# Will this change to a Trainium2 kernel pass its check?

The kernel runs 4 model parts in a row (lintf, samvit, mingru, tinystar) on the 8 cores of one Trainium2 chip. It is written with Tile and Bass and kept as a source tree under src/, which a build step joins into one file. The check builds it, runs it in the instruction-level simulator with the race detector on, and compares the outputs with a reference. The source before the change passes.

## The change

~~~diff
--- a/src/mingru/mlp.py
+++ b/src/mingru/mlp.py
@@ -14,15 +14,15 @@
 def early(p):
     t = p.t
     chain(p, residual(p), [(t("m.order"), t("m.y1")[:, 0:512]), bias_row(p, t("m.rows"), 0, ALL, C.ROWS)], p.bank[RESIDUAL].free, part="first")
-def onto(p, n, mark, bank, free=None):
-    src, dst = p.bank[bank].ap[:, 0 : 4 * C.ROWS].rearrange("p (k r) -> p k r", k=4), p.t("m.yT")[:, n, :, :]
+def onto(p, mark, bank):
+    src, dst = p.bank[bank].ap[:, 0 : 4 * C.ROWS].rearrange("p (k r) -> p k r", k=4), p.t("m.yT")
     m = p.bank[bank].free = p.dve.after(mark).tensor_copy(dst, src)
     outs = [residual(p)[:, j * 128 : j * 128 + 128] for j in range(4)]
-    return add_rows(p, outs, dst, [m, free])
+    return add_rows(p, outs, dst, m)
 def stage(p, trail):
     t, rows = p.t, C.ROWS
     steps = [(r, t("m.gT")[:, r, :]) for r in range(8)]
-    x1 = onto(p, 0, turned_product(p, p.bank[2], t("m.wo"), steps, rows, 4, trail.there), 2)
+    x1 = onto(p, turned_product(p, p.bank[2], t("m.wo"), steps, rows, 4, trail.there), 2)
     spin(p, 1, 6)
     root = t("root")[:, 0:1]
     m = mean_square(p, residual(p), t("m.xn2"), t("root")[:, 1:2], root, C.EPS, x1)
@@ -40,7 +40,7 @@
                 view = lambda bank: bank.ap[:, 0 : 4 * rows].rearrange("p (n r) -> p n r", n=4)
                 g = p.act.after(m).activation(t("m.sg")[:, 4 * c : 4 * c + 4, :], view(p.bank[gb]), FN.Silu)
         hid.append(p.dve.after(m, g).tensor_tensor(t("m.hid")[:, 4 * c : 4 * c + 4, :], view(p.bank[ub]), t("m.sg")[:, 4 * c : 4 * c + 4, :], ALU.mult))
-    steps = [(j, t("m.hid")[:, j, :], hid[j // 4], p.stream.mark("m.down")) for j in range(12)]
-    m = onto(p, 1, turned_product(p, p.bank[0], t("m.down"), steps, rows, 4), 0, xn)
+    steps = [(t("m.hid")[:, j, :], t("m.down")[:, j, :], hid[j // 4], p.stream.mark("m.down")) for j in range(12)]
+    m = chain(p, residual(p), steps, xn, part="next")
     return p.dve.after(m).tensor_copy(t("m.y2"), residual(p))
 
--- a/src/mingru/plan.py
+++ b/src/mingru/plan.py
@@ -43,7 +43,7 @@
         ("m.sg", (128, 12, 40), F32),
         ("m.hid", (128, 12, 40), BF16),
         ("m.y2", (40, 512), BF16),
-        ("m.yT", (128, 2, 4, 40), BF16),
+        ("m.yT", (128, 4, 40), BF16),
     ]),
 ]
 
--- a/src/mingru/scan.py
+++ b/src/mingru/scan.py
@@ -5,15 +5,15 @@
 def ahead(p):
     t = p.t
     m = columns(p, t("m.cols")[:, 0:2], [(t("m.vec"), [slice(0, 128)])], 2, p.stream.mark("m.vec"), p.act)
-    p.pool.after(m).tensor_scalar(t("m.cols")[:, 2:3], t("m.cols")[:, 1:2], C.SHIFT, 0.5, ALU.add, ALU.mult)
-def stage(p, pieces):
+    return p.pool.after(m).tensor_scalar(t("m.cols")[:, 2:3], t("m.cols")[:, 1:2], C.SHIFT, 0.5, ALU.add, ALU.mult)
+def stage(p, pieces, columns_ready):
     t, cols = p.t, p.t("m.cols")
     f, u, y = (p.bank[b].ap[:, 0 : C.LENGTH] for b in (4, 5, 6))
     x = t("m.pieces").rearrange("p r (k m j) -> p k m r j", k=4, j=4)
     over = lambda w: [(w[:, k, :], x[:, k, 0:10, :, :]) for k in range(4)]
     mf, mu, my = chain(p, f, over(t("m.wf")), [pieces.there, p.stream.mark("m.wf", "m.wu", "m.wy"), [p.bank[b].free for b in (4, 5, 6)]]), chain(p, u, over(t("m.wu"))), chain(p, y, over(t("m.wy")))
     th, keep, feed, trail, side = (t("m." + n) for n in ("th", "keep", "feed", "trail", "side"))
-    a = p.act.after(mf).activation(th, f, FN.Tanh, bias=cols[:, 2:3], scale=0.5)
+    a = p.act.after(mf, columns_ready).activation(th, f, FN.Tanh, bias=cols[:, 2:3], scale=0.5)
     k = p.dve.after(a).tensor_scalar(keep, th, 0.5, 0.5, ALU.mult, ALU.add)
     b = p.pool.after(a).tensor_scalar(feed, th, -0.5, 0.5, ALU.mult, ALU.add)
     d = p.dve.after(mu, b).scalar_tensor_tensor(feed, u, cols[:, 0:1], feed, ALU.add, ALU.mult)
--- a/src/schedule.py
+++ b/src/schedule.py
@@ -32,9 +32,10 @@
     for batches in (first, second, m_own[1:], [kn], m_own[:1], [vec], m_late, t_first, [vn], t_late):
         p.stream.add(batches)
 def ahead(p):
-    m_scan.ahead(p)
+    ready = m_scan.ahead(p)
     t_query.ahead(p)
     p.dve.tensor_scalar(p.t("t.eighth"), p.t("t.rows")[0:2, :], 0.125, None, ALU.mult)
+    return ready
 def run(tc, ins, outs):
     with ExitStack() as stack, tc.manual_schedule():
         p = Program(tc, ins, outs, PLAN, stack)
@@ -70,13 +71,13 @@
             p.stream.through("m.gate", after=halves.here)
         with p.section("mingru"):
             p.act.engine.preload_act_table(FN.Silu)
-            ahead(p)
             piece = m_windows.stage(p, None)
             pieces = exchange.gather(p, "pieces", t("m.pieces"), t("m.piece").rearrange("p k r -> p (k r)"), piece)
             p.stream.through("m.up", after=pieces.here)
+            ready = ahead(p)
             t_keys.turn(p, range(0, 12), (4, 5, 6, 7), t_keys.double(p))
             warm.spin(p, 1, 7)
-            g = m_scan.stage(p, pieces)
+            g = m_scan.stage(p, pieces, ready)
             trail = exchange.scatter(p, "trail", t("m.gT"), t("m.g"), g)
             p.stream.through("m.down", after=trail.here)
             m_mlp.early(p)
~~~

## Review

The diff moves ahead(p) behind the gather, changes the tile m.yT and replaces onto by chain for the down product. This look opens src/schedule.py, the file of the last hunks: what stands in ahead, and which stages and streams surround its old and new place?

~~~text
$ cat -n src/schedule.py | sed -n '1,80p'
1	from contextlib import ExitStack
2	from src.common import consts, exchange, outputs, slots, warm
3	from src.common.isa import ALU, FN
4	from src.common.program import Program
5	from src.lintf import attend as l_attend
6	from src.lintf import loads as l_loads
7	from src.lintf import mix as l_mix
8	from src.lintf import mlp as l_mlp
9	from src.lintf import plan as l_plan
10	from src.mingru import loads as m_loads
11	from src.mingru import mlp as m_mlp
12	from src.mingru import plan as m_plan
13	from src.mingru import scan as m_scan
14	from src.mingru import windows as m_windows
15	from src.samvit import attend as s_attend
16	from src.samvit import loads as s_loads
17	from src.samvit import mlp as s_mlp
18	from src.samvit import plan as s_plan
19	from src.samvit import scores as s_scores
20	from src.tinystar import attend as t_attend
21	from src.tinystar import keys as t_keys
22	from src.tinystar import loads as t_loads
23	from src.tinystar import mlp as t_mlp
24	from src.tinystar import plan as t_plan
25	from src.tinystar import query as t_query
26	from src.tinystar import total as t_total
27	PLAN = [*consts.PLAN, *slots.PLAN, *l_plan.PLAN, *s_plan.PLAN, *m_plan.PLAN, *t_plan.PLAN]
28	def fill(p, core):
29	    first, second = s_loads.batches(p, core)
30	    m_own, m_late = m_loads.batches(p)
31	    vec, kn, vn, t_first, t_late = t_loads.batches(p, core)
32	    for batches in (first, second, m_own[1:], [kn], m_own[:1], [vec], m_late, t_first, [vn], t_late):
33	        p.stream.add(batches)
34	def ahead(p):
35	    m_scan.ahead(p)
36	    t_query.ahead(p)
37	    p.dve.tensor_scalar(p.t("t.eighth"), p.t("t.rows")[0:2, :], 0.125, None, ALU.mult)
38	def run(tc, ins, outs):
39	    with ExitStack() as stack, tc.manual_schedule():
40	        p = Program(tc, ins, outs, PLAN, stack)
41	        t, nc = p.t, p.nc
42	        p.stream.add(l_loads.batches(p))
43	        side = nc.vector.snap(nc.vector.partition_id() // 4)
44	        p.gathered = slots.gathered(p)
45	        with p.section("lintf"):
46	            p.stream.through("l.rows2")
47	            core = nc.sync.partition_id()
48	            fill(p, core)
49	            consts.make(p)
50	            nc.gpsimd.remote_dma_hostgen_rebase()
51	            k, mine = l_attend.stage(p)
52	            states = exchange.gather(p, "states", t("l.states"), t("l.mine").rearrange("p j f -> p (j f)"), mine)
53	            p.stream.through("s.rows", after=states.here)
54	            y = l_mlp.stage(p, l_mix.stage(p, k, states))
55	            warm.spin(p, 0, 10)
56	            rows = exchange.swap(p, "rows", t("l.pair")[:, 0, :], t("l.pair")[:, 1, :], y)
57	            p.stream.through("s.far", after=rows.here)
58	        with p.section("samvit"):
59	            s_attend.ahead(p)
60	            s_attend.prepare(p)
61	            qk, v = s_attend.stage(p, side)
62	            m_windows.prepare(p)
63	            mT = s_scores.stage(p, qk, v)
64	            heads = exchange.swap(p, "heads", t("s.other"), t("s.mT").rearrange("p j r -> p (j r)"), mT)
65	            p.stream.through("s.down1", after=heads.here)
66	            s_mlp.early(p, mT)
67	            part = s_mlp.stage(p, heads)
68	            exchange.to_first(p, "y0", [(p.gathered["y0"], t("l.pair")[:, 1, :])], None)
69	            halves = exchange.scatter(p, "halves", t("s.halves"), t("s.part"), part, "R (m S j) c -> S (R m j) c", m=4, j=4)
70	            p.stream.through("m.gate", after=halves.here)
71	        with p.section("mingru"):
72	            p.act.engine.preload_act_table(FN.Silu)
73	            ahead(p)
74	            piece = m_windows.stage(p, None)
75	            pieces = exchange.gather(p, "pieces", t("m.pieces"), t("m.piece").rearrange("p k r -> p (k r)"), piece)
76	            p.stream.through("m.up", after=pieces.here)
77	            t_keys.turn(p, range(0, 12), (4, 5, 6, 7), t_keys.double(p))
78	            warm.spin(p, 1, 7)
79	            g = m_scan.stage(p, pieces)
80	            trail = exchange.scatter(p, "trail", t("m.gT"), t("m.g"), g)
~~~

Line 73 ran ahead before m_windows.stage and the gather, and ahead holds m_scan.ahead, t_query.ahead and a write of t.eighth on line 37. The new place follows line 76. From the scan hunk: which engines write and read m.cols, and does any reader lack a wait?

~~~text
$ cat -n src/mingru/scan.py | sed -n '1,40p'
1	from src.common.isa import ALU, FN
2	from src.common.mm import chain
3	from src.common.vectors import columns
4	from src.mingru import config as C
5	def ahead(p):
6	    t = p.t
7	    m = columns(p, t("m.cols")[:, 0:2], [(t("m.vec"), [slice(0, 128)])], 2, p.stream.mark("m.vec"), p.act)
8	    p.pool.after(m).tensor_scalar(t("m.cols")[:, 2:3], t("m.cols")[:, 1:2], C.SHIFT, 0.5, ALU.add, ALU.mult)
9	def stage(p, pieces):
10	    t, cols = p.t, p.t("m.cols")
11	    f, u, y = (p.bank[b].ap[:, 0 : C.LENGTH] for b in (4, 5, 6))
12	    x = t("m.pieces").rearrange("p r (k m j) -> p k m r j", k=4, j=4)
13	    over = lambda w: [(w[:, k, :], x[:, k, 0:10, :, :]) for k in range(4)]
14	    mf, mu, my = chain(p, f, over(t("m.wf")), [pieces.there, p.stream.mark("m.wf", "m.wu", "m.wy"), [p.bank[b].free for b in (4, 5, 6)]]), chain(p, u, over(t("m.wu"))), chain(p, y, over(t("m.wy")))
15	    th, keep, feed, trail, side = (t("m." + n) for n in ("th", "keep", "feed", "trail", "side"))
16	    a = p.act.after(mf).activation(th, f, FN.Tanh, bias=cols[:, 2:3], scale=0.5)
17	    k = p.dve.after(a).tensor_scalar(keep, th, 0.5, 0.5, ALU.mult, ALU.add)
18	    b = p.pool.after(a).tensor_scalar(feed, th, -0.5, 0.5, ALU.mult, ALU.add)
19	    d = p.dve.after(mu, b).scalar_tensor_tensor(feed, u, cols[:, 0:1], feed, ALU.add, ALU.mult)
20	    s = p.act.after(my).activation(side, y, FN.Silu)
21	    d = p.dve.after(k, d).tensor_tensor_scan(trail, keep, feed, 0.0, ALU.mult, ALU.add)
22	    split = lambda x, first, n: x[:, first : first + 8 * n].rearrange("p (m s j) -> p s m j", s=8, j=4)
23	    for c, (dst, first, n) in enumerate(((slice(0, C.CRIT), 8 * C.REST, C.CRIT), (slice(C.CRIT, C.ROWS), 0, C.REST))):
24	        out = t("m.g")[:, :, dst].rearrange("p s (m j) -> p s m j", j=4)
25	        m = p.dve.after(d, s).tensor_tensor(out, split(trail, first, n), split(side, first, n), ALU.mult)
26	    return m
~~~

Lines 75, 76 and 80 of src/schedule.py call exchange.gather, the stream and exchange.scatter, and ahead moves past the first two. This look opens src/common/exchange.py: which engines does the gather occupy, and what do here and there stand for?

~~~text
$ cat -n src/common/exchange.py | sed -n '1,75p'
1	from concourse.libnrt import CoreAddress, get_dma_mask_from_physical, logical_to_physical_core_id
2	from concourse.replica_groups import get_cc_xor_peer_info
3	from src.common.isa import GROUP
4	from src.common.lanes import Mark
5	CORES_PER_NODE = 128
6	TO_FIRST = 4 * 16 + 4 * 8
7	class Sent:
8	    def __init__(self, here, there):
9	        self.here, self.there = here, there
10	def _semaphores(p, name):
11	    return [p.tc.alloc_semaphore(f"{name}_{end}", fresh=True) for end in ("in", "out")]
12	def _track(p, arrived, n, dst, sent, m, src):
13	    p.foreign += [(arrived, n, dst), (sent, m, src)]
14	    return Sent(Mark(sent, m), Mark(arrived, n))
15	def flat(marks):
16	    if isinstance(marks, (list, tuple)):
17	        return [m for part in marks for m in flat(part)]
18	    return [] if marks is None else [marks]
19	def _broadcast(p, name, dst, src, ready, **how):
20	    arrived, sent = _semaphores(p, name)
21	    pool, last = p.nc.gpsimd, flat(ready)
22	    p.pool.after(last[:-1])
23	    if not p.entered:
24	        how["bir_kernel_barrier"], p.entered = GROUP, True
25	    trigger = pool.remote_dma_broadcast_einops(dst, src, remote_sem=arrived, local_sem=sent, **how)
26	    if last:
27	        trigger.wait_op(last[-1].sem, last[-1].count, "sem-ge")
28	    return _track(p, arrived, trigger.ins.remote_sem_inc(), dst, sent, pool.remote_dma_broadcast_local_sem_inc, src)
29	def gather(p, name, every, mine, ready):
30	    return _broadcast(p, name, every, mine, ready, repeat="R p f -> S p R f")
31	def scatter(p, name, out, mine, ready, pattern="R p S f -> S p R f", **sizes):
32	    return _broadcast(p, name, out, mine, ready, rearrange=pattern, sizes=sizes or None)
33	def swap(p, name, theirs, mine, ready):
34	    arrived, sent = _semaphores(p, name)
35	    pool = p.nc.gpsimd
36	    for arm in pool.switch_core_id(n=CORES_PER_NODE):
37	        peer = get_cc_xor_peer_info(arm.logical, 4)
38	        pool.wait_ge(ready.sem, ready.count)
39	        pool.remote_dma(theirs, mine, remote_sem=arrived, local_sem=sent, pid=peer.peer_pid, routing_id=peer.peer_routing_id, dma_engine_mask=peer.peer_dma_mask)
40	    n = bin(peer.peer_dma_mask).count("1")
41	    return _track(p, arrived, n, theirs, sent, n, mine)
42	def to_first(p, name, pieces, ready):
43	    arrived, sent = _semaphores(p, name)
44	    pool = p.nc.gpsimd
45	    for arm in pool.switch_core_id(n=CORES_PER_NODE):
46	        rank = arm.logical % 8
47	        here, there = (logical_to_physical_core_id(k) for k in (arm.logical, arm.logical - rank))
48	        first, mask = CoreAddress.from_physical(there), get_dma_mask_from_physical(here, there)
49	        for m in flat(ready):
50	            pool.wait_ge(m.sem, m.count)
51	        for gathered, mine in pieces:
52	            pool.remote_dma(gathered[:, rank, :], mine, remote_sem=arrived, local_sem=sent, pid=first.pnc, routing_id=first.rid, dma_engine_mask=mask)
53	        own = len(pieces) * bin(mask).count("1")
54	        if rank:
55	            pool.nop().then_inc(arrived, len(pieces) * TO_FIRST)
56	        if own < len(pieces) * 16:
57	            pool.nop().then_inc(sent, len(pieces) * 16 - own)
58	    for gathered, mine in pieces:
59	        p.foreign += [(arrived, len(pieces) * TO_FIRST, gathered), (sent, len(pieces) * 16, mine)]
~~~

The Tanh on line 16 of src/mingru/scan.py reads cols column 2, written on the pool engine by line 8, and before the change waits for mf alone. The gather puts its trigger and its wait on gpsimd. From the mlp hunk: which accesses to residual, m.yT, m.down and the banks surround the replaced onto?

~~~text
$ cat -n src/mingru/mlp.py | sed -n '1,50p'
1	from src.common.isa import ALU, FN
2	from src.common.mm import bias_row, chain
3	from src.common.norm import mean_square
4	from src.common.turn import bf16, turn
5	from src.common.thin import add_rows, turned_product
6	from src.common.vectors import FOUR
7	from src.common.warm import spin
8	from src.mingru import config as C
9	ALL = slice(0, 512)
10	RESIDUAL = 7
11	RING = ((1, 2), (3, 4), (5, 6))
12	def residual(p):
13	    return p.bank[RESIDUAL].ap[: C.ROWS, :]
14	def early(p):
15	    t = p.t
16	    chain(p, residual(p), [(t("m.order"), t("m.y1")[:, 0:512]), bias_row(p, t("m.rows"), 0, ALL, C.ROWS)], p.bank[RESIDUAL].free, part="first")
17	def onto(p, n, mark, bank, free=None):
18	    src, dst = p.bank[bank].ap[:, 0 : 4 * C.ROWS].rearrange("p (k r) -> p k r", k=4), p.t("m.yT")[:, n, :, :]
19	    m = p.bank[bank].free = p.dve.after(mark).tensor_copy(dst, src)
20	    outs = [residual(p)[:, j * 128 : j * 128 + 128] for j in range(4)]
21	    return add_rows(p, outs, dst, [m, free])
22	def stage(p, trail):
23	    t, rows = p.t, C.ROWS
24	    steps = [(r, t("m.gT")[:, r, :]) for r in range(8)]
25	    x1 = onto(p, 0, turned_product(p, p.bank[2], t("m.wo"), steps, rows, 4, trail.there), 2)
26	    spin(p, 1, 6)
27	    root = t("root")[:, 0:1]
28	    m = mean_square(p, residual(p), t("m.xn2"), t("root")[:, 1:2], root, C.EPS, x1)
29	    xn = p.dve.after(m).scalar_tensor_tensor(t("m.xn2"), residual(p), root[:rows, :], t("m.gm"), ALU.mult, ALU.mult)
30	    (m,) = turn(p, t("m.xn2"), (0,), (FOUR,), xn)
31	    h2 = p.dve.after(m).tensor_copy(t("m.h2T"), bf16(p.bank[0])[:, 0 : 4 * rows].rearrange("p (k r) -> p k r", k=4))
32	    p.stream.through("t.wv", after=h2)
33	    hid = []
34	    for c, (gb, ub) in enumerate(RING):
35	        for b, w in ((gb, t("m.gate")), (ub, t("m.up"))):
36	            for n in range(4):
37	                j = 4 * c + n
38	                m = chain(p, p.bank[b].ap[:, n * rows : n * rows + rows], [(w[:, k, j * 128 : j * 128 + 128], t("m.h2T")[:, k, :]) for k in range(4)], [h2, p.stream.mark("m.gate", "m.up"), p.bank[b].free])
39	            if b == gb:
40	                view = lambda bank: bank.ap[:, 0 : 4 * rows].rearrange("p (n r) -> p n r", n=4)
41	                g = p.act.after(m).activation(t("m.sg")[:, 4 * c : 4 * c + 4, :], view(p.bank[gb]), FN.Silu)
42	        hid.append(p.dve.after(m, g).tensor_tensor(t("m.hid")[:, 4 * c : 4 * c + 4, :], view(p.bank[ub]), t("m.sg")[:, 4 * c : 4 * c + 4, :], ALU.mult))
43	    steps = [(j, t("m.hid")[:, j, :], hid[j // 4], p.stream.mark("m.down")) for j in range(12)]
44	    m = onto(p, 1, turned_product(p, p.bank[0], t("m.down"), steps, rows, 4), 0, xn)
45	    return p.dve.after(m).tensor_copy(t("m.y2"), residual(p))
~~~

The trigger waits on gpsimd for the last mark and other marks go through p.pool.after, while both new and old code call chain from src.common.mm, imported in src/mingru/scan.py line 2. What do chain and bias_row do with start, stop, part and bank waits?

~~~text
$ cat -n src/common/mm.py | sed -n '1,70p'
1	def chain(p, out, steps, ready=None, part=None):
2	    for i, (a, b, *marks) in enumerate(steps):
3	        last = i == len(steps) - 1
4	        lane = p.pe.after(ready, marks)
5	        m = (lane if last else lane.quiet).matmul(out, a, b, start=part != "next" and i == 0, stop=last, skip_group_check=part is not None)
6	    return m
7	def rows_by(xT, w, cols):
8	    return [(xT[:, k, :], w[:, k, cols]) for k in range(xT.shape[1])]
9	def cols_by(xT, w, cols):
10	    return [(w[:, k, cols], xT[:, k, :]) for k in range(xT.shape[1])]
11	def bias_row(p, stack, i, cols, rows):
12	    n = i + 1
13	    return (p.t("ident")[:n, i : i + 1].to_broadcast([n, rows]), stack[:n, cols])
14	def bias_col(p, stack, i, cols, rows):
15	    n = i + 1
16	    return (stack[:n, cols], p.t("ident")[:n, i : i + 1].to_broadcast([n, rows]))
~~~

In src/common/mm.py chain part next drops start and sets skip_group_check, and it multiplies m.hid slices by m.down slices directly. The call that runs lines 34 to 37 of src/schedule.py moves as a block and line 37 writes t.eighth. Who reads t.eighth and t.rows, and how large are the tiles?

~~~text
$ grep -rnE 't\.eighth|"t\.rows|"m\.down|"m\.vec|"m\.cols|"m\.yT|"t\.q|def (columns|add_rows|turned_product|ahead|through|mark|turn|double|spin|after|quiet)\b|\.alloc|tile_pool|"m\.up|"m\.pieces|"m\.piece"' src
src/tinystar/query.py:8:def ahead(p):
src/tinystar/query.py:18:    p.zeros = [pool.memset(t("t.qq"), 0.0), pool.memset(t("t.pr")[:, :, 1, 320:384], 0.0)]
src/tinystar/query.py:46:    q = p.dve.after(q).tensor_scalar(t("t.qT"), t("t.hf"), C.SCALE, None, ALU.mult)
src/tinystar/query.py:47:    s = chain(p, p.bank[0].ap[:, 0 : 6 * B], [(t("t.swap"), t("t.qT").rearrange("p k r -> p (k r)"))], [q, p.bank[0].free])
src/tinystar/query.py:50:    for lo, even, odd in ((0, t("t.qT"), swapped), (64, swapped, t("t.qT"))):
src/tinystar/query.py:52:            dst, part = t("t.qq")[lo : lo + 64, :, first : first + 6], src[lo : lo + 64, :, :].rearrange("p k r -> p r k")
src/tinystar/query.py:59:    k = chain(p, kb.ap[:, 0:B], cols_by(t("t.hT"), wk, slice(0, 128)) + [bias_col(p, t("t.rows"), C.ROW_K, slice(0, 128), B)], [hT, p.doubled])
src/tinystar/query.py:64:    steps = rows_by(t("t.hT"), t("t.wv"), slice(0, 64)) + [bias_row(p, t("t.rows"), C.ROW_V, slice(0, 64), B)]
src/tinystar/mlp.py:31:        steps = [(t("t.sel"), t("t.x1")[:, C.COLS[c]]), bias_row(p, t("t.eighth"), C.ROW_DOWN, C.COLS[c], C.TOTAL)] + [(t("t.hid")[:, j, :], t("t.down")[:, j, C.COLS[c]], hid[j], p.stream.mark("t.down")) for j in range(3)]
src/tinystar/plan.py:9:        ("t.rows", (4, 768), BF16),
src/tinystar/plan.py:10:        ("t.eighth", (2, 768), BF16),
src/tinystar/plan.py:34:        ("t.qT", (128, 6, 12), BF16),
src/tinystar/plan.py:35:        ("t.qq", (128, 12, 32), BF16),
src/tinystar/loads.py:30:            (t("t.rows")[0:1, :], row("b_o")),
src/tinystar/loads.py:31:            (t("t.rows")[1:2, :], row("b_down")),
src/tinystar/loads.py:32:            (t("t.rows")[2:3, 0:64], row("b_k")),
src/tinystar/loads.py:33:            (t("t.rows")[2:3, 64:128], row("b_k")),
src/tinystar/loads.py:34:            (t("t.rows")[3:4, 0:64], row("b_v")),
src/tinystar/attend.py:16:            m = (lane if last else lane.quiet).matmul(pair[out, half, 0:384], t("t.qq")[lo : lo + 64, b, :], t("t.kT")[lo : lo + 64, b, :, :].rearrange("p i n -> p (i n)"), start=True, stop=True)
src/tinystar/residual.py:12:        bias = bias_col(p, t("t.rows"), C.ROW_O, slice(j * 128, j * 128 + 128), B)
src/tinystar/keys.py:2:def turn(p, seqs, banks, ready=None):
src/tinystar/keys.py:13:def double(p):
src/samvit/attend.py:11:def ahead(p):
src/schedule.py:34:def ahead(p):
src/schedule.py:37:    p.dve.tensor_scalar(p.t("t.eighth"), p.t("t.rows")[0:2, :], 0.125, None, ALU.mult)
src/schedule.py:75:            pieces = exchange.gather(p, "pieces", t("m.pieces"), t("m.piece").rearrange("p k r -> p (k r)"), piece)
src/schedule.py:76:            p.stream.through("m.up", after=pieces.here)
src/schedule.py:81:            p.stream.through("m.down", after=trail.here)
src/common/slots.py:8:    ("m.pieces", (128, 8, 192), BF16),
src/common/turn.py:4:def turn(p, src, banks, tiles, ready):
src/common/warm.py:1:def spin(p, bank, count, after=None):
src/common/arena.py:47:            self.placed[name] = self.nc.alloc_sbuf_tensor_at(name, list(shape), dtype, offset=self.base + at)
src/common/stream.py:12:        self.ring = [program.tc.alloc_semaphore(f"load{i}") for i in range(RING)]
src/common/stream.py:19:    def through(self, name, after=None):
src/common/stream.py:51:    def mark(self, *names):
src/common/lanes.py:17:    def after(self, *marks):
src/common/vectors.py:24:def columns(p, cols, parts, bank, ready, lane):
src/common/thin.py:1:def turned_product(p, bank, w, steps, rows, tiles, ready=None, onto=False):
src/common/thin.py:10:def add_rows(p, outs, src, mark, fresh=()):
src/common/exchange.py:11:    return [p.tc.alloc_semaphore(f"{name}_{end}", fresh=True) for end in ("in", "out")]
(59 lines in all)
~~~

The last hunk of src/mingru/plan.py shrinks m.yT from two blocks of four rows of 40 to one, and whatever is placed by the plan may move. This look opens that plan: which tiles stand after m.yT, how are offsets or places given, and what shape has m.down?

~~~text
$ cat -n src/mingru/plan.py | sed -n '1,60p'
1	from src.common.arena import pack
2	from src.common.isa import BF16, F32
3	FIRST, A, G, M, T = "l_attend", "m_scan", "m_gates", "m_mlp", "t_attend"
4	PLAN = [
5	    *pack("const", 8608, (FIRST, M), [
6	        ("m.vec", (2, 128), BF16),
7	        ("m.cols", (128, 3), F32),
8	        ("m.rows", (1, 512), BF16),
9	        ("m.ga", (64, 512), BF16),
10	        ("m.gm", (40, 512), BF16),
11	        ("m.fold", (128, 64), BF16),
12	        ("m.order", (64, 40), BF16),
13	    ]),
14	    *pack("w3", 0, (FIRST, M), [
15	        ("m.wy", (128, 4, 128), BF16),
16	        ("m.wu", (128, 4, 128), BF16),
17	        ("m.wf", (128, 4, 128), BF16),
18	        ("m.wo", (128, 8, 512), BF16),
19	    ]),
20	    *pack("w1", 0, ("s_attend", M), [
21	        ("m.gate", (128, 4, 1536), BF16),
22	        ("m.up", (128, 4, 1536), BF16),
23	        ("m.down", (128, 12, 512), BF16),
24	    ]),
25	    *pack("act", 0, (A, T), [("m.y1", (64, 768), BF16)]),
26	    *pack("act", 2048, (A, M), [
27	        ("m.total", (64, 2), F32),
28	        ("m.junk", (64, 512), BF16),
29	        ("m.xn", (64, 512), BF16),
30	        ("m.piece", (128, 4, 48), BF16),
31	    ]),
32	    *pack("act", 5120, (A, M), [
33	        ("m.th", (128, 320), F32),
34	        ("m.keep", (128, 320), F32),
35	        ("m.feed", (128, 320), F32),
36	        ("m.trail", (128, 320), F32),
37	        ("m.side", (128, 320), F32),
38	        ("m.g", (128, 8, 40), BF16),
39	    ]),
40	    *pack("act", 12288, (A, T), [
41	        ("m.xn2", (40, 512), BF16),
42	        ("m.h2T", (128, 4, 40), BF16),
43	        ("m.sg", (128, 12, 40), F32),
44	        ("m.hid", (128, 12, 40), BF16),
45	        ("m.y2", (40, 512), BF16),
46	        ("m.yT", (128, 2, 4, 40), BF16),
47	    ]),
48	]
~~~

m.yT closes its pack in src/mingru/plan.py, so nothing of that pack stands after it, and m.down is twelve blocks of 512 columns. The grep placed t_query.ahead at src/tinystar/query.py line 8. Which banks, engines and waits does it use, now next to the turn and spin on lines 77 and 78 of src/schedule.py?

~~~text
$ cat -n src/tinystar/query.py | sed -n '1,45p'
1	from src.common.isa import ALU, FN
2	from src.common.mm import bias_col, bias_row, chain, cols_by, rows_by
3	from src.common.norm import centred, statistics
4	from src.common.turn import bf16
5	from src.common.vectors import JOINED, REPEATED, SIX, columns
6	from src.tinystar import config as C
7	B = C.SEQS
8	def ahead(p):
9	    t, pool = p.t, p.pool
10	    parts = [(t("t.wide"), JOINED), (t("t.wide"), SIX), (t("t.tall"), [slice(0, 128)])]
11	    columns(p, t("t.cols"), parts, 3, p.stream.mark("t.vec"), p.act)
12	    pool.tensor_copy(t("t.swap")[:, 0:64], t("ident")[:, 64:128])
13	    pool.tensor_copy(t("t.swap")[:, 64:128], t("ident")[:, 0:64])
14	    pool.after(p.stream.mark("t.vec")).tensor_copy(t("t.sel"), t("t.pick"))
15	def prepare(p):
16	    pool, t = p.pool, p.t
17	    p.act.engine.preload_act_table(FN.Exp)
18	    p.zeros = [pool.memset(t("t.qq"), 0.0), pool.memset(t("t.pr")[:, :, 1, 320:384], 0.0)]
19	def affine(p, out, src, tiles, gain, bias, mark):
20	    four = p.t("t.cols")[:, tiles : tiles + 24].rearrange("p (k v) -> p k v", v=4)
21	    column = lambda v: four[:, :, v : v + 1].to_broadcast([128, 6, B])
22	    m = p.dve.after(mark).tensor_tensor(p.t("t.hf"), src, column(gain), ALU.mult)
23	    return p.dve.after(m).tensor_tensor(out, p.t("t.hf"), column(bias), ALU.add)
24	def turned(p, xn, tiles, bank, mark):
25	    dst = bf16(p.bank[bank])[:, 0 : 6 * B]
26	    for n, s in enumerate(tiles):
27	        lane = p.pe.after(mark, p.bank[bank].free)
28	        m = (lane if n == 5 else lane.quiet).transpose(dst[:, n * B : n * B + B], xn[:, s], p.t("ident")[:B, :B])
29	    return m, dst.rearrange("p (k r) -> p k r", k=6)
30	def stage(p):
31	    t, cols = p.t, p.t("t.cols")
32	    x = t("m.y2")[:B, :]
33	    root = statistics(p, x, C.CHUNKS, t("stat"), t("mean"), t("root")[:, 0:1], C.EPS, None)
34	    xn = centred(p, t("t.xn")[:, 0:512], x, t("mean"), t("root")[:, 0:1], root)
35	    m, src = turned(p, t("t.xn")[:, 0:512], REPEATED, 0, xn)
36	    hT = affine(p, t("t.hT"), src, C.TILES_A, C.GAIN_A, C.BIAS_A, m)
37	    p.bank[0].free = hT
38	    p.doubled = p.dve.tensor_copy(t("t.wk")[:, :, 1, :], t("t.wk")[:, :, 0, :])
39	    p.stream.through("t.down", after=hT)
40	    q, qb = None, p.bank[1]
41	    for j in range(6):
42	        q = chain(p, qb.ap[:, j * B : j * B + B], cols_by(t("t.hT"), t("t.wq"), slice(j * 128, j * 128 + 128)), hT)
43	    out = qb.ap[:, 0 : 6 * B].rearrange("p (k r) -> p k r", k=6)
44	    bias = cols[:, C.BIAS_Q : C.BIAS_Q + 6].rearrange("p (k a) -> p k a", a=1).to_broadcast([128, 6, B])
45	    q = p.dve.after(q).tensor_tensor(t("t.hf"), out, bias, ALU.add)
~~~

The grep placed columns at src/common/vectors.py line 24, called on line 7 of src/mingru/scan.py with bank 2 and the act lane. Which bank accesses does it make, does it set or await the free mark, and which instruction does its returned mark stand for?

~~~text
$ cat -n src/common/vectors.py | sed -n '1,45p'
1	from src.common.isa import BF16
2	def every(step, k, start=0):
3	    return slice(start + k, start + 128 * step, step)
4	FOUR = [every(4, k) for k in range(4)]
5	SIX = [every(6, k) for k in range(6)]
6	JOINED = FOUR + [every(2, k, 512) for k in range(2)]
7	REPEATED = FOUR + [every(2, k) for k in range(2)]
8	def tiled(src, joined=False):
9	    if joined:
10	        return [src[0:512, :].rearrange("(p k) n -> p k n", k=4), src[512:768, :].rearrange("(p k) n -> p k n", k=2)]
11	    return src.rearrange("(p k) n -> p k n", p=128)
12	def pieces(tile, src, first, last, step):
13	    return [(tile[:, k : k + step, :], src[:, k : k + step, :]) for k in range(first, last, step)]
14	def wide_loads(vectors, stack):
15	    return [(stack[i : i + 1, : v.shape[0]], v.rearrange("(a n) -> a n", a=1)) for i, v in enumerate(vectors)]
16	def tall_loads(vectors, stack):
17	    loads, at = [], 0
18	    for v in vectors:
19	        n = v.shape[0] // 128
20	        loads.append((stack[at : at + n, :], v.rearrange("(a n) -> a n", n=128)))
21	        at += n
22	    assert at == stack.shape[0]
23	    return loads
24	def columns(p, cols, parts, bank, ready, lane):
25	    dst = p.bank[bank].ap.bitcast(BF16)
26	    at, todo = 0, [(stack, s) for stack, slices in parts for s in slices]
27	    for i, (stack, s) in enumerate(todo):
28	        rows = stack.shape[0]
29	        step = rows + rows % 2
30	        lane_ = p.pe.after(ready, p.ident_ready, p.bank[bank].free)
31	        m = (lane_ if i == len(todo) - 1 else lane_.quiet).transpose(dst[:, at : at + rows], stack[:, s], p.t("ident")[:rows, :rows])
32	        at += step
33	    src = dst[:, 0:at]
34	    out = lane.after(m).copy(cols[:, 0:at], src) if lane is p.act else lane.after(m).tensor_copy(cols[:, 0:at], src)
35	    p.bank[bank].free = out
36	    return out
~~~

The grep placed after at src/common/lanes.py line 17, and the Tanh wait on columns_ready depends on it. How does after turn marks into waits, does it drop marks held to be covered already, and how do counts advance on each engine?

~~~text
$ cat -n src/common/lanes.py | sed -n '1,70p'
1	EPOCH = [0]
2	class Mark:
3	    def __init__(self, sem, count):
4	        self.sem, self.count, self.epoch = sem, count, EPOCH[0]
5	class Quiet:
6	    def __init__(self, lane):
7	        self.lane = lane
8	    def __getattr__(self, op):
9	        return lambda *args, **how: self.lane.issue(op, False, args, how)
10	class Lane:
11	    def __init__(self, name, engine, sem):
12	        self.name, self.engine, self.sem = name, engine, sem
13	        self.quiet = Quiet(self)
14	        self.begin()
15	    def begin(self):
16	        self.count, self.covered, self.seen, self.touched = 0, True, {}, {}
17	    def after(self, *marks):
18	        for m in marks:
19	            if isinstance(m, (list, tuple)):
20	                self.after(*m)
21	            elif m is not None and m.epoch == EPOCH[0] and self.seen.get(id(m.sem), 0) < m.count:
22	                self.engine.wait_ge(m.sem, m.count)
23	                self.seen[id(m.sem)] = m.count
24	        return self
25	    def issue(self, op, marked, args, how):
26	        for a in (*args, *how.values()):
27	            tensor = getattr(a, "tensor", None)
28	            if tensor is not None and tensor.name not in self.touched:
29	                self.touched[tensor.name] = a
30	        inst = getattr(self.engine, op)(*args, **how)
31	        self.covered = marked
32	        if not marked:
33	            return None
34	        inst.then_inc(self.sem, 1)
35	        self.count += 1
36	        return Mark(self.sem, self.count)
37	    def __getattr__(self, op):
38	        return lambda *args, **how: self.issue(op, True, args, how)
~~~

Lane.after keeps seen counts per semaphore and waits on higher ones; columns awaits and sets bank free with the act copy as mark. The calls of p.stream.mark for m.vec and t.vec now stand after through m.up on line 76, and src/common/stream.py has a ring of load semaphores. Can later loads reuse and satisfy the counts behind such a mark?

~~~text
$ cat -n src/common/stream.py | sed -n '1,65p'
1	from src.common.isa import F32
2	from src.common.lanes import Mark
3	RING = 32
4	IN_FLIGHT = 4_000_000
5	LARGE = 60_000
6	class Batch:
7	    def __init__(self, name, loads, queue="sync"):
8	        self.name, self.loads, self.queue = name, loads, queue
9	class Stream:
10	    def __init__(self, program):
11	        self.nc = program.nc
12	        self.ring = [program.tc.alloc_semaphore(f"load{i}") for i in range(RING)]
13	        self.order, self.issued = [], 0
14	        self.begin()
15	    def begin(self):
16	        self.count, self.live, self.done, self.flying = [0] * RING, {}, [], []
17	    def add(self, batches):
18	        self.order += batches
19	    def through(self, name, after=None):
20	        self.hold(after)
21	        while True:
22	            batch = self.order.pop(0)
23	            self.issue(batch)
24	            if batch.name == name:
25	                return
26	    def hold(self, mark):
27	        if mark is not None:
28	            self.nc.sync.wait_ge(mark.sem, mark.count)
29	    def issue(self, batch):
30	        large = size_of(batch.loads[0][0]) >= LARGE
31	        groups = [[load] for load in batch.loads] if large else [batch.loads]
32	        self.live[batch.name] = [self.load(group, getattr(self.nc, batch.queue)) for group in groups]
33	    def load(self, loads, engine):
34	        slot = self.issued % RING
35	        self.issued += 1
36	        if self.count[slot]:
37	            engine.wait_ge(self.ring[slot], self.count[slot])
38	        self.count[slot] += 16 * len(loads)
39	        mark = Mark(self.ring[slot], self.count[slot])
40	        if engine is self.nc.sync:
41	            self.make_room(sum(size_of(dst) for dst, _ in loads), mark)
42	        for dst, src in loads:
43	            engine.dma_start(out=dst, in_=src).then_inc(self.ring[slot], 16)
44	        self.done += [(mark, dst) for dst, _ in loads]
45	        return mark
46	    def make_room(self, size, mark):
47	        while self.flying and sum(n for n, _ in self.flying) + size > IN_FLIGHT:
48	            _, oldest = self.flying.pop(0)
49	            self.nc.sync.wait_ge(oldest.sem, oldest.count)
50	        self.flying.append((size, mark))
51	    def mark(self, *names):
52	        return [self.live.get(n) for n in names]
53	    def finish(self, done):
54	        for mark, ap in self.done:
55	            t = ap.tensor
56	            done.setdefault((mark.sem, mark.count), []).append(t[tuple(slice(None) for _ in t.shape)])
57	def size_of(ap):
58	    n = 4 if ap.dtype == F32 else 2
59	    for k in ap.shape:
60	        n *= k
61	    return n
~~~

Within a section, Stream waits for a slot's previous count before reloading it, so a count behind an older mark is met first; no load overtakes it. Open: columns now follows m_windows.stage, line 74 of src/schedule.py. Does src/mingru/windows.py use banks 2 or 3, m.cols or t.cols, and does it set free after its last bank reader?

~~~text
$ cat -n src/mingru/windows.py | sed -n '1,60p'
1	from src.common.isa import ALU, FN
2	from src.common.mm import chain
3	from src.common.turn import bf16, turn
4	from src.common.vectors import FOUR
5	from src.mingru import config as C
6	N = C.OWN
7	def prepare(p):
8	    t, ident = p.t, p.t("ident")
9	    p.pool.tensor_tensor(t("m.fold"), ident[:, 0:64], ident[:, 64:128], ALU.add)
10	    p.pool.tensor_copy(t("m.order")[:, 0 : C.CRIT], ident[:N, C.REST : C.ROWS])
11	    p.pool.tensor_copy(t("m.order")[:, C.CRIT : C.ROWS], ident[:N, 0 : C.REST])
12	def stage(p, halves):
13	    t, fold, src = p.t, p.t("m.fold"), p.t("s.halves")
14	    low, twin, high = p.bank[0], p.bank[1], p.bank[2]
15	    a = chain(p, low.ap[:N, :], [(fold, src[:, 0:512])], [halves, low.free])
16	    b = chain(p, twin.ap[:N, :], [(fold, src[:, 0:512])], twin.free)
17	    c = chain(p, high.ap[:N, 0:256], [(fold, src[:, 512:768])], high.free)
18	    y = p.dve.after(a).tensor_copy(t("m.y1")[:, 0:512], low.ap[:N, :])
19	    total, root = t("m.total")[:, 0:1], t("m.total")[:, 1:2]
20	    s = p.act.after(b).activation(t("m.junk"), twin.ap[:N, :], FN.Square, accum_out=total)
21	    s = p.dve.after(s).tensor_scalar(root, total, 1.0 / C.WIDTH, C.EPS, ALU.mult, ALU.add)
22	    s = p.pool.after(s).tensor_tensor(root, root, t("half")[:N, :], ALU.pow)
23	    xn = p.dve.after(y, s).scalar_tensor_tensor(t("m.xn"), t("m.y1")[:, 0:512], root, t("m.ga"), ALU.mult, ALU.mult)
24	    c = p.act.after(c).copy(t("m.y1")[:, 512:768], high.ap[:N, 0:256])
25	    (m,) = turn(p, t("m.xn"), (3,), (FOUR,), xn)
26	    turned = bf16(p.bank[3])[:, 0 : 4 * N].rearrange("p (k r) -> p k r", k=4)
27	    piece = p.dve.after(m).tensor_copy(t("m.piece"), turned[:, :, 0 : C.SENT])
28	    low.free, twin.free, high.free, p.bank[3].free = y, s, c, piece
29	    return piece
~~~

Windows uses banks 2 and 3, and line 28 sets free to their last readers: the act copy c and the DVE copy piece; columns awaits both. m.cols and t.cols are not named there. Unread: src/common/thin.py, src/common/program.py, src/mingru/loads.py and the placement code, so section boundaries and load order stay partly inferred. Does the changed kernel pass?

## Verdict

1. The change runs ahead after the gather, makes Tanh wait on columns_ready, shrinks m.yT and accumulates the down product directly into residual.
2. Weightiest risk, m.cols: formerly pool wrote column 2 before the gather trigger, and pieces.there led through mf to Tanh. That order is gone. scan.py line 8 now returns the pool mark and line 16 awaits it; Lane.after really issues the wait. The DVE read of column 0 follows b, which follows Tanh. Closed.
3. Banks 2 and 3: windows.py line 28 sets free to the last readers; vectors.py line 30 awaits it. Closed.
4. Deadlock: the pool trigger awaits piece, which needs nothing from ahead; ahead awaits bank readers, not peers. No cycle appears.
5. Loads: stream.py line 37 awaits a slot's old count before reuse, so marks stay valid. Windows reads m.ga without a load mark; likely the section boundary orders it, as for s.halves with None. program.py and loads.py were not read; open, weighed as small.
6. Down product: m.hid slices (128 by 40) times m.down slices (128 by 512) fit residual; part next keeps the sums. Steps await hid, m.down and xn; hid follows h2, the last bank 0 reader, so the lost free mark is harmless. thin.py was not read, so the column order is likely equal.
7. m.yT is last in its pack, so no offset in it moves.

Forecast: passes.

## The check

~~~text
tile_stack_lintf_samvit_mingru_tinystar.py: 46 modules, 1576 lines
Relative error of output 0 in the simulator: 2.730e-03
Relative error of output 1 in the simulator: 4.127e-03
Relative error of output 2 in the simulator: 5.168e-03
Relative error of output 3 in the simulator: 6.173e-03
1 passed
~~~

## What the pass rests on

The check printed one pass with relative errors of 2.730e-03 to 6.173e-03. The safety likely rests on columns_ready in the Tanh wait. mf awaits banks 4 to 6, which t_keys.turn uses after ahead. Which engines free these banks and what does double wait on, so could a pool mark order Tanh anyway?

~~~text
$ cat -n src/tinystar/keys.py | sed -n '1,40p'
1	from src.common.turn import bf16
2	def turn(p, seqs, banks, ready=None):
3	    t = p.t
4	    for n, b in enumerate(seqs):
5	        bank = p.bank[banks[n % len(banks)]]
6	        dst = bf16(bank)[:, 0:384]
7	        for i in range(3):
8	            lane = p.pe.after(ready, bank.free)
9	            src = t("t.kn")[:, b, 2 * i : 2 * i + 2, :].rearrange("p j e -> p (j e)")
10	            m = (lane if i == 2 else lane.quiet).transpose(dst[:, i * 128 : i * 128 + 128], src, t("ident"))
11	        out = t("t.kT")[:, b, :, :].rearrange("p i n -> p (i n)")
12	        bank.free = p.dve.after(m).tensor_copy(out, dst) if n % 2 else p.act.after(m).copy(out, dst)
13	def double(p):
14	    t = p.t
15	    return p.dve.tensor_copy(t("t.kn")[64:128, :, 5, :], t("t.kn")[0:64, :, 5, :])
~~~

Lines 10 to 12 of src/tinystar/keys.py free the banks with DVE and act copies, and line 15 is a DVE copy, so those lines give no pool mark to mf. The gather trigger now stands on pool ahead of the column write. Does the kernel fail when Tanh waits for mf alone?

The wait of Tanh on columns_ready orders the pool write of column 2 of m.cols, src/mingru/scan.py line 8, before its read as bias on the act engine, line 16. Before the change the pool write stood ahead of the gather trigger and reached Tanh through pieces.there and mf. With ahead behind the gather, the lines read show no other path from that write to act: the banks are freed by DVE and act. Without the wait, the race detector should report a data race on m.cols, even if pool likely finishes first in time.

~~~diff
--- a/src/mingru/scan.py
+++ b/src/mingru/scan.py
@@ -13,7 +13,7 @@
     over = lambda w: [(w[:, k, :], x[:, k, 0:10, :, :]) for k in range(4)]
     mf, mu, my = chain(p, f, over(t("m.wf")), [pieces.there, p.stream.mark("m.wf", "m.wu", "m.wy"), [p.bank[b].free for b in (4, 5, 6)]]), chain(p, u, over(t("m.wu"))), chain(p, y, over(t("m.wy")))
     th, keep, feed, trail, side = (t("m." + n) for n in ("th", "keep", "feed", "trail", "side"))
-    a = p.act.after(mf, columns_ready).activation(th, f, FN.Tanh, bias=cols[:, 2:3], scale=0.5)
+    a = p.act.after(mf).activation(th, f, FN.Tanh, bias=cols[:, 2:3], scale=0.5)
     k = p.dve.after(a).tensor_scalar(keep, th, 0.5, 0.5, ALU.mult, ALU.add)
     b = p.pool.after(a).tensor_scalar(feed, th, -0.5, 0.5, ALU.mult, ALU.add)
     d = p.dve.after(mu, b).scalar_tensor_tensor(feed, u, cols[:, 0:1], feed, ALU.add, ALU.mult)
~~~

Data race: the build likely succeeds and the simulator's race detector should raise RaceCondition on m.cols, between the pool tensor_scalar of line 8 and the act Tanh of line 16 in src/mingru/scan.py.

~~~text
tile_stack_lintf_samvit_mingru_tinystar.py: 46 modules, 1576 lines
E   concourse.bass_interp.WorkerRaceCondition: Worker process crashed during simulation: 1 (exit code 1), 2 (exit code 1), 3 (exit code 1), 4 (exit code 1), 5 (exit code 1), 6 (exit code 1), 7 (exit code 1), 8 (exit code 1)
E   Worker 1 raised bass_rust.RaceCondition: Single-core race (core 0)
E   READ(timed_kernel/m.cols_2383) without proper synchronization with prior op WRITE(timed_kernel/m.cols_2383) which is Pool instruction #20, but this READ is only synchronized with Pool instructions through #19.
E   Prior Instruction I-2389 :  PL TensorScalarPtr wait:S[lane_act]>=65 out=[dt.float32@timed_kernel/m.cols_2383_set+2:[[3, 128], [1, 1]]] in=[dt.float32@timed_kernel/m.cols_2383_set+1:[[3, 128], [1, 1]], 1.5, 0.5] op0=AluOpType.add reverse0=False op1=AluOpType.mult reverse1=False apply_transpose=False is_tensor_scalar_addr=False is_scalar_tensor_tensor=False is_tensor_tensor_scan=False negate_second_output=False  update:S[lane_pool]++1 layer=timed_kernel
E   Current Instruction I-2515 : ACT Activation wait:S[lane_pe]>=84 out=[dt.float32@timed_kernel/m.th_2509_set:[[320, 128], [1, 320]]] in=[dt.float32@pair2_set:[[1024, 128], [1, 320]], dt.float32@timed_kernel/m.cols_2383_set+2:[[3, 128], [1, 1]], 0.5, 0] func=ActivationFunctionType.Tanh  update:S[lane_act]++1 layer=timed_kernel
E   Prior WRITE AP: PhysicalAccessPattern(ap=[[3, 128], [1, 1]], offset=2, dtype=dt.float32, dynamic_ap_info=None, memref='timed_kernel/m.cols_2383', memsetref='timed_kernel/m.cols_2383_set', shape_register=None, bass_ap=None)
E   Current READ AP: PhysicalAccessPattern(ap=[[3, 128], [1, 1]], offset=2, dtype=dt.float32, dynamic_ap_info=None, memref='timed_kernel/m.cols_2383', memsetref='timed_kernel/m.cols_2383_set', shape_register=None, bass_ap=None)
E   Shadow view of prior WRITE:834
E   Shadow view of current READ:834
E   Prior Instruction Traceback:
E     File "test_sim_stack_lintf_samvit_mingru_tinystar.py", line 1161, in test_tile_stack_lintf_samvit_mingru_tinystar
E       _rtest()
E     File "test_sim_stack_lintf_samvit_mingru_tinystar.py", line 867, in test_tile_stack_lintf_samvit_mingru_tinystar
E       _ret = tile_stack_lintf_samvit_mingru_tinystar_kernel(tc, ins, outs)
E     File "src/main.py:16, in tile_stack_lintf_samvit_mingru_tinystar_kernel
E       schedule__run(tc, ins, outs)
E     File "src/schedule.py:77, in schedule__run
E       ready = schedule__ahead(p)
E     File "src/schedule.py:35, in schedule__ahead
E       ready = mingru_scan__ahead(p)
E     File "src/mingru/scan.py:8, in mingru_scan__ahead
E       return p.pool.after(m).tensor_scalar(t("m.cols")[:, 2:3], t("m.cols")[:, 1:2], mingru_config__SHIFT, 0.5, common_isa__ALU.add, common_isa__ALU.mult)
E     File "src/common/lanes.py:38, in <lambda>
E       return lambda *args, **how: self.issue(op, True, args, how)
E     File "src/common/lanes.py:30, in issue
E       inst = getattr(self.engine, op)(*args, **how)
E   Current Instruction Traceback:
E     File "test_sim_stack_lintf_samvit_mingru_tinystar.py", line 1161, in test_tile_stack_lintf_samvit_mingru_tinystar
E       _rtest()
E     File "test_sim_stack_lintf_samvit_mingru_tinystar.py", line 867, in test_tile_stack_lintf_samvit_mingru_tinystar
E       _ret = tile_stack_lintf_samvit_mingru_tinystar_kernel(tc, ins, outs)
E     File "src/main.py:16, in tile_stack_lintf_samvit_mingru_tinystar_kernel
E       schedule__run(tc, ins, outs)
E     File "src/schedule.py:80, in schedule__run
E       g = mingru_scan__stage(p, pieces, ready)
E     File "src/mingru/scan.py:16, in mingru_scan__stage
E       a = p.act.after(mf).activation(th, f, common_isa__FN.Tanh, bias=cols[:, 2:3], scale=0.5)
E     File "src/common/lanes.py:38, in <lambda>
E       return lambda *args, **how: self.issue(op, True, args, how)
E     File "src/common/lanes.py:30, in issue
E       inst = getattr(self.engine, op)(*args, **how)
E   caused by RuntimeError: in instruction I-2515: OpDebugInfo(OpDebugInfoData { op_name: None, tensorizer_id: None, filename: Some("tile_stack_lintf_samvit_mingru_tinystar.py"), lineno: Some(94), bass_funcname: Some("common_lanes__Lane.issue"), kernel_name: Some("test_tile_stack_lintf_samvit_mingru_tinystar:timed_kernel"), 
E   (The other workers' errors are in this exception's `raised`, and on stderr.)
1 failed
~~~

## Why

In src/mingru/scan.py, Pool writes column 2 of m.cols (line 8) and the Tanh on the act engine (line 16) reads it as bias. Before the change that write stood on Pool ahead of line 22 of src/mingru/windows.py; line 23 awaits line 22, piece follows, the gather trigger awaits piece, and pieces.there led through mf to Tanh. Now the write stands behind line 22 and the trigger on Pool, and columns_ready supplies the order. With only that wait removed, the run raised RaceCondition: the write was Pool instruction #20, the read synchronized with Pool only through #19. The runs do not isolate the direct down product or the smaller m.yT.

The m.cols read held with the write ahead of the gather, or behind it with columns_ready awaited; it failed with the write behind and no such wait.

Read before the verdict: src/schedule.py:1-80, src/mingru/scan.py:1-40, src/common/exchange.py:1-75, src/mingru/mlp.py:1-50, src/common/mm.py:1-70, src/mingru/plan.py:1-60, src/tinystar/query.py:1-45, src/common/vectors.py:1-45, src/common/lanes.py:1-70, src/common/stream.py:1-65, src/mingru/windows.py:1-60.
